# Will this change to a Trainium2 kernel pass its check?

The kernel runs 3 model parts in a row (falcon3, mt5d, qwen306) on the 8 cores of one Trainium2 chip. It is written with Tile and Bass and kept as a source tree under src/, which a build step joins into one file. The check builds it, runs it in the instruction-level simulator with the race detector on, and compares the outputs with a reference. The source before the change passes.

## The change

~~~diff
--- a/src/common/kernel.py
+++ b/src/common/kernel.py
@@ -22,5 +22,4 @@
         self.batch = [Batch(self, f"c{i}", line) for i, line in enumerate((self.A, self.A, self.G))]
         self.y0_all = nc.dram_tensor("y0_all", [256, 2048], BF16)
         self.y1_all = nc.dram_tensor("y1_all", [192, 768], BF16)
-        self.tail_all = nc.dram_tensor("tail_all", [256, 384], BF16)
 
--- a/src/falcon3/wo.py
+++ b/src/falcon3/wo.py
@@ -40,5 +40,5 @@
 def send_squares(k):
     k.x.gather(k.f.ssq_all[:], k.f.ssq[:], "R p f -> S (R p) f")
 def send_residual(k):
-    k.x.scatter(k.f.x1_own[:], k.f.x1b[:], "R p S f -> S p R f", block=True)
+    k.x.scatter(k.f.x1_own[:], k.f.x1b[:], "R p S f -> S p R f")
 
--- a/src/mt5d/attention.py
+++ b/src/mt5d/attention.py
@@ -2,6 +2,7 @@
 from src.common.arena import BF16
 from src.common.kernel import X
 from src.common.warm import warm
+from src.mt5d import out
 from src.mt5d.config import SCALE
 def scores(k, g):
     p = k.m
@@ -40,13 +41,11 @@
     p = k.m
     rows = p.rows
     turns = [turned(k, g, rows[g]) for g in range(3)]
-    b = k.bank[6]
-    for h in range(12):
+    def product(h, out):
         g, i = h // 4, h % 4
         k.P.wait(turns[g])
-        out = b[64 * (h % 2):64 * (h % 2) + 64, 32 * (h // 2):32 * (h // 2) + 32]
         for u in range(2):
             mm = k.pe.matmul(out, p.v_all[u][:, 64 * h:64 * h + 64], p.pT[g][:, u, 32 * i:32 * i + 32], start=u == 0, stop=u == 1, skip_group_check=True)
-    k.V.wait(k.P.up(mm))
-    p.mix_in = k.V.up(k.dve.tensor_copy(p.mix[:], b[:, 0:192].rearrange("p (i n) -> p i n", i=6)))
+        return mm
+    out.mix(k, (6, 0), product)
 
--- a/src/mt5d/cross.py
+++ b/src/mt5d/cross.py
@@ -2,7 +2,7 @@
 from src.common.arena import BF16
 from src.common.kernel import X
 from src.common.warm import warm
-from src.mt5d import memory
+from src.mt5d import memory, out
 from src.mt5d.config import SCALE
 def scores(k, g):
     p = k.m
@@ -23,15 +23,18 @@
     k.dve.reduce_max(m, b[0][:], X)
     ready = softmax.shift(k, m, SCALE, k.V.up(k.dve.reduce_max(m2, b[1][:, 0:128], X)), m2)
     softmax.exps(k, p.cp[g][:, 0:512], b[0][:], m, SCALE, r, ready)
-    return softmax.exps(k, p.cp[g][:, 512:640], b[1][:, 0:128], m, SCALE, r2, ready)
+    tails = p.cp[g][:, 512:640].rearrange("p (u b n) -> p b u n", u=2, b=4)
+    return softmax.exps(k, tails, b[1][:, 0:128].rearrange("p (b u n) -> p b u n", b=4, u=2), m, SCALE, r2, ready)
 def turned(k, g, rows, free):
     p = k.m
     b = k.bank[6 + g % 2].bitcast(BF16)
     k.P.wait(rows, free)
     for t in range(5):
-        full = k.pe.transpose(b[:, 128 * t:128 * t + 128], p.cp[g][:, 128 * t:128 * t + 128], k.c.ident[:])
+        k.pe.transpose(b[:, 128 * t:128 * t + 128], p.cp[g][:, 128 * t:128 * t + 128], k.c.ident[:])
+    for u in range(2):
+        full = k.pe.transpose(b[64 - 64 * u:128 - 64 * u, 640:768], p.cp[g][:, 512 + 64 * u:576 + 64 * u], k.c.ident[:])
     k.V.wait(k.P.up(full))
-    return k.V.up(k.dve.tensor_copy(p.cpT[g][:], b[:, 0:640].rearrange("p (t n) -> p t n", t=5)))
+    return k.V.up(k.dve.tensor_copy(p.cpT[g][:], b[:, 0:768].rearrange("p (t n) -> p t n", t=6)))
 def first(k):
     p = k.m
     full = [scores(k, g) for g in range(3)]
@@ -45,14 +48,12 @@
     turns = []
     for g in range(3):
         turns.append(turned(k, g, rows[g], turns[0] if g == 2 else None))
-    b = k.bank[0]
     k.P.wait(exp[0])
-    for h in range(12):
+    def product(h, out):
         g, i = h // 4, h % 4
         k.P.wait(turns[g])
-        out = b[64 * (h % 2):64 * (h % 2) + 64, 32 * (h // 2):32 * (h // 2) + 32]
-        for t in range(5):
-            mm = k.pe.matmul(out, memory.values(k, h, t), p.cpT[g][:, t, 32 * i:32 * i + 32], start=t == 0, stop=t == 4, skip_group_check=True)
-    k.A.wait(k.P.up(mm))
-    p.mix_in = k.A.up(k.act.copy(p.mix[:], b[:, 0:192].rearrange("p (i n) -> p i n", i=6)))
+        for n, (values, keys, t) in enumerate(memory.values(k, h)):
+            mm = k.pe.matmul(out, values, p.cpT[g][keys, t, 32 * i:32 * i + 32], start=n == 0, stop=n == 5, skip_group_check=True)
+        return mm
+    out.mix(k, (0, 1), product)
 
--- a/src/mt5d/load.py
+++ b/src/mt5d/load.py
@@ -19,8 +19,8 @@
         paired(k, "w" + n, "w_" + n, 3)
 def second(k):
     plain(k, "wo", "w_o", 3)
+def third(k):
     paired(k, "wcq", "w_cq", 3)
-def third(k):
     plain(k, "wco", "w_co", 3)
     paired(k, "gate", "w_gate")
     paired(k, "up", "w_up")
--- a/src/mt5d/memory.py
+++ b/src/mt5d/memory.py
@@ -31,16 +31,16 @@
     p = k.m
     k.x.gather(p.ck_all[:], p.ck[:].rearrange("p m n -> p (m n)"), "R p f -> S p R f")
     k.x.gather(p.cv_all[:], p.cv[:], "R p f -> S p R f")
-    k.x.gather(k.tail_all[:, :], p.cv2[:], "R p f -> S (R p) f")
-def tail(k):
-    p = k.m
-    k.sp.dma_start(out=p.cv_tail[:].rearrange("p (a f) -> p a f", a=2), in_=k.tail_all[:, :].rearrange("(a p) f -> p a f", a=2))
+    for u in range(2):
+        k.x.gather(p.cv_tail[u][:], p.cv2[16 * u:16 * u + 16, :], "R p f -> S (R p) f")
 def keys(k, h, lo, hi):
     m, i = h // 2, h % 2
     a, j = m // 3, m % 3
     return k.m.ck_all[64 * i:64 * i + 64, 4 * a:4 * a + 4, 160 * j + lo:160 * j + hi]
-def values(k, h, tile):
-    if tile == 4:
-        return k.m.cv_tail[:, 64 * h:64 * h + 64]
-    return k.m.cv_all[:, 4 * (h // 6) + tile, 64 * (h % 6):64 * (h % 6) + 64]
+def values(k, h):
+    a, j = h // 6, h % 6
+    dims = slice(64 * j, 64 * j + 64)
+    whole = [(k.m.cv_all[:, 4 * a + t, dims], slice(128), t) for t in range(4)]
+    rows = slice(64 * a, 64 * a + 64)
+    return whole + [(k.m.cv_tail[u][rows, dims], rows, 4 + (u ^ a)) for u in range(2)]
 
--- a/src/mt5d/out.py
+++ b/src/mt5d/out.py
@@ -1,9 +1,26 @@
 from src.common.kernel import ALU
-from src.common.products import columns
+from src.common.tokens import pairs
+def mix(k, banks, product):
+    p = k.m
+    p.mix_in = []
+    for half, (bank, line, copy) in enumerate(zip(banks, (k.A, k.V), (k.act.copy, k.dve.tensor_copy))):
+        b = k.bank[bank]
+        for h in range(6 * half, 6 * half + 6):
+            at = 32 * (h // 2 - 3 * half)
+            mm = product(h, b[64 * (h % 2):64 * (h % 2) + 64, at:at + 32])
+        line.wait(k.P.up(mm))
+        to = p.mix[:, 3 * half:3 * half + 3, :]
+        p.mix_in.append(line.up(copy(to, b[:, 0:96].rearrange("p (i n) -> p i n", i=3))))
 def add_to_x(k, name, bank):
     p = k.m
-    w = getattr(p, name)
-    k.P.wait(p.mix_in, *p.w_in[name])
-    k.V.wait(columns(k, k.bank[bank], w, p.mix, 6, 6, 32), p.x_in)
-    p.x_in = k.V.up(k.dve.tensor_tensor(p.x[:], k.bank[bank][:, 0:192].rearrange("p (i n) -> p i n", i=6), p.x[:], ALU.add))
+    w, b = getattr(p, name), k.bank[bank]
+    k.P.wait(*p.w_in[name])
+    for half in range(2):
+        k.P.wait(p.mix_in[half])
+        for i in range(6):
+            for j in range(3 * half, 3 * half + 3):
+                mm = k.pe.matmul(b[:, 32 * i:32 * i + 32], w[:, j, pairs(i)], p.mix[:, j, :], start=i == 0 and j == 0, stop=j == 5,
+                                 skip_group_check=True)
+    k.V.wait(k.P.up(mm), p.x_in)
+    p.x_in = k.V.up(k.dve.tensor_tensor(p.x[:], b[:, 0:192].rearrange("p (i n) -> p i n", i=6), p.x[:], ALU.add))
 
--- a/src/mt5d/plan.py
+++ b/src/mt5d/plan.py
@@ -16,7 +16,7 @@
         D = a.region("D")
         self.ck_all = D.take("m_ck_all", [128, 8, 480], BF16, (F_FFN, M_CROSS))
         self.cv_all = D.take("m_cv_all", [128, 8, 384], BF16, (F_FFN, M_CROSS))
-        self.cv_tail = D.take("m_cv_tail", [128, 768], BF16, (F_FFN, M_CROSS))
+        self.cv_tail = [D.take(f"m_cv_tail{u}", [128, 384], BF16, (F_FFN, M_CROSS)) for u in range(2)]
         A = a.region("A")
         for n, last in (("wq", M_QKV), ("wk", M_QKV), ("wv", M_QKV), ("wo", M_MID), ("wcq", M_MID)):
             setattr(self, n, A.take("m_" + n, [128, 6, 768], BF16, (F_FFN, last)))
@@ -48,7 +48,8 @@
         self.pT = [S.take(f"m_pT{i}", [96, 2, 128], BF16, (M_SELF, M_SELF)) for i in range(3)]
         S = a.region("S", 13, 8)
         self.cp = [S.take(f"m_cp{i}", [128, 640], BF16, (M_CROSS, M_CROSS)) for i in range(3)]
-        self.cpT = [S.take(f"m_cpT{i}", [128, 5, 128], BF16, (M_CROSS, M_CROSS)) for i in range(3)]
+        over_k = a.region("B0", 18)
+        self.cpT = [(over_k if i == 2 else S).take(f"m_cpT{i}", [128, 6, 128], BF16, (M_CROSS, M_CROSS)) for i in range(3)]
         E = a.region("E", 8, 8)
         self.hn = E.take("m_hn", [128, 6, 24], BF16, (M_CO, M_FFN))
         self.hid = E.take("m_hid", [128, 2, 192], BF16, (M_FFN, M_FFN))
--- a/src/schedule.py
+++ b/src/schedule.py
@@ -36,12 +36,11 @@
     with Section(k):
         memory.turn(k)
         memory.project(k)
-        warm(k, 4, 4)
     for t in range(2):
         with Section(k):
             if t == 0:
                 k.w.hold_sent(p.mix[1])
-                load.gate_up(k, 0)
+                load.gate_up(k, 0, "gate")
             wo.run(k, t)
         wo.send(k, t)
     with Section(k):
@@ -50,9 +49,9 @@
         warm(k, 4, 20)
     wo.send_squares(k)
     wo.send_residual(k)
-    memory.send(k)
     with Section(k):
         k.w.hold_sent(p.x1g[1])
+        load.gate_up(k, 0, "up")
         for group in (1, 2, 3):
             load.gate_up(k, group)
         load.down(k)
@@ -66,8 +65,8 @@
     with Section(k):
         k.w.hold_sent(k.f.part[0])
         m_load.first(k, "vq")
+        m_load.second(k)
         down.product(k, range(6, 13))
-    memory.tail(k)
     with Section(k):
         tables(k, LN_EXP)
         qkv.begin(k, reduce.add_up(k, 0, 4, k.V))
@@ -78,13 +77,15 @@
     with Section(k):
         qkv.keys_values(k, factor)
     qkv.send(k)
+    memory.send(k)
     with Section(k):
         k.w.hold_sent(p.k)
-        m_load.second(k)
         m_load.third(k)
         qkv.query(k, "wq", 4, factor)
         warm(k, 7, 6)
     with Section(k):
+        q_load.keys(k, 0, 8)
+        q_load.front(k)
         m_attention.first(k)
     with Section(k):
         m_attention.second(k)
@@ -95,23 +96,21 @@
         k.G.wait(p.q_in)
     down.send(k, 1)
     with Section(k):
-        q_load.keys(k, 0, 8)
         cross.first(k)
     with Section(k):
         cross.second(k)
-        out.add_to_x(k, "wco", 1)
+        out.add_to_x(k, "wco", 4)
         p.norm.begin(p.x[:], "mt5d_g_m", p.x_in)
         p.norm.scaled(k.bank[2], p.hn[:], (3, 3))
     k.x.gather(p.h_all[:], p.hn[:].rearrange("p i n -> p (i n)"), "R p f -> S p R f")
     with Section(k):
         tables(k, GELU)
         k.w.hold_sent(p.hn)
-        q_load.front(k)
-        q_load.values(k, 0, 1)
+        q_load.values(k, 0, 8)
         reduce.add_up(k, 1, 4, k.A)
         k.turner.run(k, 7, (5, 6, 7))
     with Section(k):
-        q_load.values(k, 1, 5)
+        q_load.rest(k)
         m_ffn.run(k)
     m_ffn.send(k)
 def qwen306(k):
@@ -126,9 +125,6 @@
         reduce.rows(k, (4, 6))
     reduce.send(k)
     with Section(k):
-        k.w.hold_sent(k.m.next)
-        q_load.values(k, 5, 8)
-        q_load.rest(k)
         q_qkv.take_x(k, 4)
         warm(k, 7, 4)
         q_qkv.turn(k, *q_qkv.project(k, 5))
@@ -170,8 +166,8 @@
     m.norm = Columns(k, m_config.TILES, m_config.COLS, m_config.DIM, m.sq, m.hg, m.r)
     q.norm = Columns(k, q_config.TILES, q_config.SEQ, q_config.DIM, q.sq, q.hg, q.r)
     k.turner = cache.Turner(k)
-    into = (*f.mix_all, f.x1_all, f.ssq_all, f.x1_own, *f.part_in, m.k_all, *m.v_all, m.ck_all, m.cv_all, m.h_all, m.part_in, m.next_in, q.sum1, q.sum2)
-    k.x = Exchange(k, 22, [t[:] for t in into] + [t[:, :] for t in (k.y0_all, k.y1_all, k.tail_all)])
+    into = (*f.mix_all, f.x1_all, f.ssq_all, f.x1_own, *f.part_in, m.k_all, *m.v_all, m.ck_all, m.cv_all, *m.cv_tail, m.h_all, m.part_in, m.next_in, q.sum1, q.sum2)
+    k.x = Exchange(k, 23, [t[:] for t in into] + [t[:, :] for t in (k.y0_all, k.y1_all)])
     with tc.manual_schedule():
         falcon3(k)
         mt5d(k)
~~~

## Review

The diff moves m_cpT2 into region B0 at offset 18 and replaces m_cv_tail by two tiles in region D, in src/mt5d/plan.py. Which other tiles of that file does the plan place in B0, D and S, at which offsets and for which phases?

~~~text
$ cat -n src/mt5d/plan.py | sed -n '1,75p'
1	from src.common.arena import BF16, F32
2	from src.common.stages import F_ATT, F_DOWN2, F_FFN, F_FFN2, F_FRONT, M_CO, M_CROSS, M_FFN, M_MID, M_OUT, M_QKV, M_SELF, Q_ATT, Q_QKV
3	class Plan:
4	    def __init__(self, a):
5	        self.w_in = {}
6	        D = a.region("D")
7	        early = (F_FRONT, F_ATT)
8	        self.mem = D.take("m_mem", [128, 2, 768], BF16, early)
9	        self.memT = D.take("m_memT", [128, 6, 160], BF16, early)
10	        self.wck = D.take("m_wck", [128, 6, 384], BF16, early)
11	        self.wcv = D.take("m_wcv", [128, 6, 384], BF16, early)
12	        X = a.region("X")
13	        self.ck = X.take("m_ck", [128, 3, 160], BF16, (F_ATT, F_FFN2))
14	        self.cv = X.take("m_cv", [128, 384], BF16, (F_ATT, F_FFN2))
15	        self.cv2 = X.take("m_cv2", [32, 384], BF16, (F_ATT, F_FFN2))
16	        D = a.region("D")
17	        self.ck_all = D.take("m_ck_all", [128, 8, 480], BF16, (F_FFN, M_CROSS))
18	        self.cv_all = D.take("m_cv_all", [128, 8, 384], BF16, (F_FFN, M_CROSS))
19	        self.cv_tail = D.take("m_cv_tail", [128, 768], BF16, (F_FFN, M_CROSS))
20	        A = a.region("A")
21	        for n, last in (("wq", M_QKV), ("wk", M_QKV), ("wv", M_QKV), ("wo", M_MID), ("wcq", M_MID)):
22	            setattr(self, n, A.take("m_" + n, [128, 6, 768], BF16, (F_FFN, last)))
23	        B = a.region("B0")
24	        self.wco = B.take("m_wco", [128, 6, 768], BF16, (F_FFN2, M_CO))
25	        self.gate = B.take("m_gate", [128, 6, 256], BF16, (F_FFN2, M_FFN))
26	        self.up = B.take("m_up", [128, 6, 256], BF16, (F_FFN2, M_FFN))
27	        self.down = B.take("m_down", [128, 2, 768], BF16, (F_FFN2, M_FFN))
28	        self.k_all = B.take("m_k_all", [128, 8, 144], BF16, (M_QKV, M_SELF))
29	        self.v_all = [B.take(f"m_v_all{u}", [96, 768], BF16, (M_QKV, M_SELF)) for u in range(2)]
30	        self.h_all = B.take("m_h_all", [128, 8, 144], BF16, (M_CO, M_FFN))
31	        self.part_in = B.take("m_part_in", [128, 8, 144], BF16, (M_FFN, Q_ATT))
32	        self.next_in = B.take("m_next_in", [128, 8, 96], BF16, (M_FFN, Q_QKV))
33	        S = a.region("S", 4, 4)
34	        live = (F_DOWN2, Q_ATT)
35	        self.x = S.take("m_x", [128, 6, 32], F32, live)
36	        self.h = S.take("m_h", [128, 6, 32], BF16, live)
37	        self.hg = S.take("m_hg", [128, 6, 32], F32, live)
38	        self.sq = S.take("m_sq", [128, 6, 32], BF16, live)
39	        self.r = S.take("m_r", [128, 32], F32, live)
40	        self.q = S.take("m_q", [128, 6, 32], BF16, live)
41	        self.mix = S.take("m_mix", [128, 6, 32], BF16, live)
42	        self.mask = S.take("m_mask", [128, 192], BF16, live)
43	        self.small = S.take("m_small", [128, 16], F32, live)
44	        S = a.region("S", 13, 8)
45	        self.k = S.take("m_k", [128, 6, 24], BF16, (M_QKV, M_SELF))
46	        self.v = S.take("m_v", [32, 768], BF16, (M_QKV, M_SELF))
47	        self.p = [S.take(f"m_p{i}", [128, 192], BF16, (M_SELF, M_SELF)) for i in range(3)]
48	        self.pT = [S.take(f"m_pT{i}", [96, 2, 128], BF16, (M_SELF, M_SELF)) for i in range(3)]
49	        S = a.region("S", 13, 8)
50	        self.cp = [S.take(f"m_cp{i}", [128, 640], BF16, (M_CROSS, M_CROSS)) for i in range(3)]
51	        self.cpT = [S.take(f"m_cpT{i}", [128, 5, 128], BF16, (M_CROSS, M_CROSS)) for i in range(3)]
52	        E = a.region("E", 8, 8)
53	        self.hn = E.take("m_hn", [128, 6, 24], BF16, (M_CO, M_FFN))
54	        self.hid = E.take("m_hid", [128, 2, 192], BF16, (M_FFN, M_FFN))
55	        self.g = [E.take(f"m_g{i}", [128, 192], F32, (M_FFN, M_FFN)) for i in range(2)]
56	        self.part = E.take("m_part", [128, 8, 6, 24], BF16, (M_FFN, Q_ATT))
57	        self.next = E.take("m_next", [128, 6, 16], BF16, (M_FFN, Q_ATT))
58	        self.y1T = E.take("m_y1T", [128, 6, 24], BF16, (M_OUT, Q_ATT))
59	        self.y1r = E.take("m_y1r", [24, 768], BF16, (M_OUT, Q_ATT))
~~~

B0 has m_k_all (M_QKV to M_SELF) after 18432 bytes of wco, gate, up and down, so m_cpT2 overlays it; m_ck, m_cv and m_cv2 lie in X until F_FFN2, while memory.send moves behind qkv.send. Which plans place tiles in X, D, A, B0, and how are the stages ordered?

~~~text
$ grep -rnE 'region\(|"[A-Z]0?": |def region|def take|^[FMQ]_[A-Z0-9_, ]+ =|\("m_mem"|X\.take|D\.take|A\.take|range\([0-9]+\)$' src
src/qwen306/plan.py:6:        B = a.region("B1")
src/qwen306/plan.py:9:        self.kT = a.region("C", 16).take("q_kT", [128, 16, 512], BF16, (M_SELF, Q_ATT))
src/qwen306/plan.py:10:        C = a.region("C")
src/qwen306/plan.py:13:        self.sum1 = a.region("X").take("q_sum1", [128, 8, 128], BF16, (M_CO, Q_OUT))
src/qwen306/plan.py:14:        self.sum2 = a.region("B0", 29.5).take("q_sum2", [128, 8, 128], BF16, (M_CO, Q_OUT))
src/qwen306/plan.py:15:        A = a.region("A")
src/qwen306/plan.py:17:        self.wq = A.take("q_wq", [128, 8, 256], BF16, late)
src/qwen306/plan.py:18:        self.wk = A.take("q_wk", [128, 8, 128], BF16, late)
src/qwen306/plan.py:19:        self.wv = A.take("q_wv", [128, 8, 128], BF16, late)
src/qwen306/plan.py:20:        self.wo = A.take("q_wo", [128, 2, 1024], BF16, late)
src/qwen306/plan.py:21:        self.down = A.take("q_down", [128, 3, 1024], BF16, late)
src/qwen306/plan.py:22:        E = a.region("E", 0, 8)
src/qwen306/plan.py:46:        S = a.region("S", 8, 5)
src/qwen306/qkv.py:4:def take_x(k, bank):
src/common/stages.py:1:F_FRONT, F_ATT, F_WO, F_WO2, F_FFN, F_FFN2, F_DOWN, F_DOWN2 = range(8)
src/common/stages.py:2:M_QKV, M_SELF, M_MID, M_CROSS, M_CO, M_FFN, M_OUT = range(8, 15)
src/common/stages.py:3:Q_QKV, Q_ATT, Q_WO, Q_FFN, Q_OUT = range(15, 20)
src/common/arena.py:3:REGIONS = {"K": 7, "A": 48, "B0": 32, "B1": 32, "C": 32, "D": 15, "E": 18, "S": 21, "X": 2.5}
src/common/arena.py:29:    def region(self, name, at=0.0, size=None):
src/common/arena.py:38:    def take(self, name, shape, dtype, live):
src/common/consts.py:18:        region = k.arena.region("K")
src/mt5d/plan.py:6:        D = a.region("D")
src/mt5d/plan.py:8:        self.mem = D.take("m_mem", [128, 2, 768], BF16, early)
src/mt5d/plan.py:9:        self.memT = D.take("m_memT", [128, 6, 160], BF16, early)
src/mt5d/plan.py:10:        self.wck = D.take("m_wck", [128, 6, 384], BF16, early)
src/mt5d/plan.py:11:        self.wcv = D.take("m_wcv", [128, 6, 384], BF16, early)
src/mt5d/plan.py:12:        X = a.region("X")
src/mt5d/plan.py:13:        self.ck = X.take("m_ck", [128, 3, 160], BF16, (F_ATT, F_FFN2))
src/mt5d/plan.py:14:        self.cv = X.take("m_cv", [128, 384], BF16, (F_ATT, F_FFN2))
src/mt5d/plan.py:15:        self.cv2 = X.take("m_cv2", [32, 384], BF16, (F_ATT, F_FFN2))
src/mt5d/plan.py:16:        D = a.region("D")
src/mt5d/plan.py:17:        self.ck_all = D.take("m_ck_all", [128, 8, 480], BF16, (F_FFN, M_CROSS))
src/mt5d/plan.py:18:        self.cv_all = D.take("m_cv_all", [128, 8, 384], BF16, (F_FFN, M_CROSS))
src/mt5d/plan.py:19:        self.cv_tail = D.take("m_cv_tail", [128, 768], BF16, (F_FFN, M_CROSS))
src/mt5d/plan.py:20:        A = a.region("A")
src/mt5d/plan.py:22:            setattr(self, n, A.take("m_" + n, [128, 6, 768], BF16, (F_FFN, last)))
src/mt5d/plan.py:23:        B = a.region("B0")
src/mt5d/plan.py:33:        S = a.region("S", 4, 4)
src/mt5d/plan.py:44:        S = a.region("S", 13, 8)
src/mt5d/plan.py:49:        S = a.region("S", 13, 8)
(60 lines in all)
~~~

X holds m_ck, m_cv, m_cv2 and then q_sum1 from M_CO; A holds the Qwen tiles q_wq to q_down over the mT5 weights. Which phases and offsets do the Qwen tiles in A, B1 and C have?

~~~text
$ cat -n src/qwen306/plan.py | sed -n '1,50p'
1	from src.common.arena import BF16, F32
2	from src.common.stages import F_FFN2, M_CO, M_SELF, Q_ATT, Q_FFN, Q_OUT, Q_QKV
3	class Plan:
4	    def __init__(self, a):
5	        self.w_in = {}
6	        B = a.region("B1")
7	        self.v_past = B.take("q_v_past", [128, 16, 4, 128], BF16, (F_FFN2 + 1, Q_ATT))
8	        self.k_rows = B.take("q_k_rows", [128, 16, 4, 128], BF16, (F_FFN2 + 1, Q_QKV))
9	        self.kT = a.region("C", 16).take("q_kT", [128, 16, 512], BF16, (M_SELF, Q_ATT))
10	        C = a.region("C")
11	        self.gate = C.take("q_gate", [128, 8, 384], BF16, (M_SELF, Q_FFN))
12	        self.up = C.take("q_up", [128, 8, 384], BF16, (M_SELF, Q_FFN))
13	        self.sum1 = a.region("X").take("q_sum1", [128, 8, 128], BF16, (M_CO, Q_OUT))
14	        self.sum2 = a.region("B0", 29.5).take("q_sum2", [128, 8, 128], BF16, (M_CO, Q_OUT))
15	        A = a.region("A")
16	        late = (M_SELF, Q_OUT)
17	        self.wq = A.take("q_wq", [128, 8, 256], BF16, late)
18	        self.wk = A.take("q_wk", [128, 8, 128], BF16, late)
19	        self.wv = A.take("q_wv", [128, 8, 128], BF16, late)
20	        self.wo = A.take("q_wo", [128, 2, 1024], BF16, late)
21	        self.down = A.take("q_down", [128, 3, 1024], BF16, late)
22	        E = a.region("E", 0, 8)
23	        live = (M_CO, Q_OUT)
24	        self.qpad = E.take("q_qpad", [128, 16, 32], BF16, live)
25	        self.qrow = E.take("q_qrow", [128, 4, 32], BF16, live)
26	        self.x = E.take("q_x", [128, 8, 16], F32, live)
27	        self.x0 = E.take("q_x0", [128, 8, 16], BF16, live)
28	        self.h = E.take("q_h", [128, 8, 16], BF16, live)
29	        self.hg = E.take("q_hg", [128, 8, 16], F32, live)
30	        self.sq = E.take("q_sq", [128, 8, 16], BF16, live)
31	        self.r = E.take("q_r", [128, 16], F32, live)
32	        self.col = E.take("q_col", [16, 1], F32, live)
33	        self.u, self.usq, self.ur, self.t = (E.take("q_" + n, [128, 48], F32, live) for n in ("u", "usq", "ur", "t"))
34	        self.q = E.take("q_q", [128, 16, 2], BF16, live)
35	        self.k = E.take("q_k", [128, 16], BF16, live)
36	        self.v = E.take("q_v", [16, 128], BF16, live)
37	        self.s2 = E.take("q_s2", [128, 16], F32, live)
38	        self.small = E.take("q_small", [128, 8], F32, live)
39	        self.p = E.take("q_p", [128, 528], BF16, live)
40	        self.pT = E.take("q_pT", [128, 5, 32], BF16, live)
41	        self.mix = E.take("q_mix", [128, 2, 16], BF16, live)
42	        self.part = [E.take(f"q_part{i}", [128, 128], BF16, live) for i in range(2)]
43	        self.g = E.take("q_g", [128, 2, 48], F32, live)
44	        self.act = E.take("q_act", [128, 48], F32, live)
45	        self.hid = E.take("q_hid", [128, 3, 16], BF16, live)
46	        S = a.region("S", 8, 5)
47	        self.y2T = S.take("q_y2T", [128, 8, 16], BF16, (Q_FFN, Q_OUT))
48	        self.y2r = S.take("q_y2r", [16, 1024], BF16, (Q_FFN, Q_OUT))
~~~

The diff moves loads and sends of src/schedule.py, and the stage list has just shown the phase order F, M, Q. In which order do the sections, sends, loads and holds stand before the change, and which of them follow m_attention and cross?

~~~text
$ cat -n src/schedule.py | sed -n '24,103p'
24	        load.qkv(k)
25	        m_load.memory(k)
26	        load.wo(k)
27	        k.c.make_rest(k)
28	        front.run(k, attention.start)
29	        front.own_x(k)
30	        warm(k, 7, 2)
31	        attention.first(k)
32	    attention.send(k, 0)
33	    with Section(k):
34	        attention.second(k)
35	    attention.send(k, 1)
36	    with Section(k):
37	        memory.turn(k)
38	        memory.project(k)
39	        warm(k, 4, 4)
40	    for t in range(2):
41	        with Section(k):
42	            if t == 0:
43	                k.w.hold_sent(p.mix[1])
44	                load.gate_up(k, 0)
45	            wo.run(k, t)
46	        wo.send(k, t)
47	    with Section(k):
48	        wo.squares(k)
49	        wo.residual(k)
50	        warm(k, 4, 20)
51	    wo.send_squares(k)
52	    wo.send_residual(k)
53	    memory.send(k)
54	    with Section(k):
55	        k.w.hold_sent(p.x1g[1])
56	        for group in (1, 2, 3):
57	            load.gate_up(k, group)
58	        load.down(k)
59	        m_load.first(k, "k")
60	        ffn.run(k, lambda: tables(k, SILU))
61	        down.first(k)
62	        down.product(k, (4, 5))
63	    down.send(k, 0)
64	def mt5d(k):
65	    p = k.m
66	    with Section(k):
67	        k.w.hold_sent(k.f.part[0])
68	        m_load.first(k, "vq")
69	        down.product(k, range(6, 13))
70	    memory.tail(k)
71	    with Section(k):
72	        tables(k, LN_EXP)
73	        qkv.begin(k, reduce.add_up(k, 0, 4, k.V))
74	        qkv.mask(k)
75	        down.product(k, (13,))
76	        factor = p.norm.factors(k.bank[5], p.small[0:32, 15:16])
77	        down.product(k, (14, 15))
78	    with Section(k):
79	        qkv.keys_values(k, factor)
80	    qkv.send(k)
81	    with Section(k):
82	        k.w.hold_sent(p.k)
83	        m_load.second(k)
84	        m_load.third(k)
85	        qkv.query(k, "wq", 4, factor)
86	        warm(k, 7, 6)
87	    with Section(k):
88	        m_attention.first(k)
89	    with Section(k):
90	        m_attention.second(k)
91	        out.add_to_x(k, "wo", 7)
92	        p.norm.begin(p.x[:], "mt5d_g_c", p.x_in, p.h)
93	        warm(k, 2, 3)
94	        qkv.query(k, "wcq", 1, sums=0)
95	        k.G.wait(p.q_in)
96	    down.send(k, 1)
97	    with Section(k):
98	        q_load.keys(k, 0, 8)
99	        cross.first(k)
100	    with Section(k):
101	        cross.second(k)
102	        out.add_to_x(k, "wco", 1)
103	        p.norm.begin(p.x[:], "mt5d_g_m", p.x_in)
~~~

Schedule: keys moves from line 98 to before m_attention.first, front joins it, and m_wq and m_wk (M_QKV) end under q_wq to q_down from M_SELF in A. Which tiles and which hold or wait stand in the functions keys, front, values and rest that the schedule calls as q_load?

~~~text
$ grep -rnE '.*' src/qwen306/load.py
1:def paired(k, name, source):
2:    dst = getattr(k.q, name)
3:    src = k.ins["qwen306_" + source].rearrange("(c p m) n -> p c (m n)", p=128, m=2)
4:    k.q.w_in[name] = [k.w.load(dst, dst[:].rearrange("p (c m) n -> p c (m n)", m=2), src)]
5:def plain(k, name, source):
6:    dst = getattr(k.q, name)
7:    k.q.w_in[name] = [k.w.load(dst, dst[:], k.ins["qwen306_" + source].rearrange("(k p) n -> p k n", p=128))]
8:def past(k, name, source, lo, hi):
9:    dst = getattr(k.q, name)
10:    src = k.ins[source].rearrange("b o (p t) d -> p (b o) (t d)", p=128)
11:    for h in range(lo, hi):
12:        mark = k.w.load(dst, dst[:, 2 * h:2 * h + 2].rearrange("p b t d -> p b (t d)"), src[:, 2 * h:2 * h + 2, :])
13:        k.q.w_in.setdefault(name, []).append(mark)
14:def keys(k, lo, hi):
15:    past(k, "k_rows", "qwen306_k_past", lo, hi)
16:def front(k):
17:    for n in ("wq", "wk", "wv"):
18:        paired(k, n, "w_" + n[1:])
19:def values(k, lo, hi):
20:    past(k, "v_past", "qwen306_v_past", lo, hi)
21:def rest(k):
22:    plain(k, "wo", "w_o")
23:    paired(k, "gate", "w_gate")
24:    paired(k, "up", "w_up")
25:    plain(k, "down", "w_down")
~~~

That look into the Qwen loads leaves their writes to be placed in time. The schedule uses k.w.hold_sent before loads. Which file holds hold_sent and the loader class behind k.w?

~~~text
$ grep -rnE 'hold|class |k\.w = |self\.w = |\.G\.wait|G\.up' src
src/schedule.py:43:                k.w.hold_sent(p.mix[1])
src/schedule.py:55:        k.w.hold_sent(p.x1g[1])
src/schedule.py:67:        k.w.hold_sent(k.f.part[0])
src/schedule.py:82:        k.w.hold_sent(p.k)
src/schedule.py:95:        k.G.wait(p.q_in)
src/schedule.py:108:        k.w.hold_sent(p.hn)
src/schedule.py:123:        p.zeroed = k.G.up(k.pool.memset(p.qpad[:], 0.0))
src/schedule.py:129:        k.w.hold_sent(k.m.next)
src/qwen306/plan.py:3:class Plan:
src/qwen306/cache.py:2:class Turner:
src/qwen306/qkv.py:12:    k.G.wait(all_)
src/qwen306/qkv.py:13:    p.x_in = k.G.up(k.pool.tensor_copy(p.x[:], p.x0[:]))
src/common/arena.py:11:class Arena:
src/common/arena.py:35:class Region:
src/common/lines.py:1:class Counter:
src/common/lines.py:13:class Line(Counter):
src/common/lines.py:32:class Engine:
src/common/lines.py:44:class Section:
src/common/stream.py:3:class Stream:
src/common/stream.py:19:    def hold(self, *marks):
src/common/stream.py:21:    def hold_sent(self, tensor):
src/common/stream.py:25:    def hold_for(self, *tensors):
src/common/stream.py:29:class Batch:
src/common/consts.py:16:class Consts:
src/common/consts.py:70:            k.G.wait(self.iotas)
src/common/exchange.py:10:class Exchange:
src/common/norms.py:15:class Columns:
src/common/kernel.py:10:class Kernel:
src/common/kernel.py:21:        self.w = Stream(self)
src/mt5d/plan.py:3:class Plan:
src/mt5d/qkv.py:7:    k.G.wait(y0)
src/mt5d/qkv.py:8:    p.x_in = k.G.up(k.pool.tensor_copy(p.x[:], src))
src/build.py:43:class Module:
src/build.py:112:            self.edit(n.lineno, line.index(n.name.encode(), line.index(b"class " if isinstance(n, ast.ClassDef) else b"def ", n.col_offset) + 4), n.name, self.prefix + n.name)
src/falcon3/plan.py:4:class Plan:
src/falcon3/wo.py:32:    k.G.wait(p.x1_in)
src/falcon3/wo.py:37:    k.G.up(last)
~~~

Front loads q_wq, q_wk and q_wv (A bytes 0 to 8191, inside m_wq), and the third grep pointed to hold and hold_sent in class Stream of src/common/stream.py. What must finish before a load into an overlaid tile starts?

~~~text
$ cat -n src/common/stream.py | sed -n '1,60p'
1	from src.common.lines import Counter
2	DEPTH = 6
3	class Stream:
4	    def __init__(self, k):
5	        self.k, self.line = k, k.S
6	        self.slots = [Counter(k, f"w{i}") for i in range(DEPTH)]
7	        self.depth, self.marks, self.held = 4, [], []
8	    def load(self, tensor, dst, src):
9	        slot = self.slots[len(self.marks) % DEPTH]
10	        self.line.wait((slot, slot.n))
11	        if len(self.marks) >= self.depth:
12	            self.line.wait(self.marks[-self.depth])
13	        mark = slot.up(self.line.eng.dma_start(out=dst, in_=src), 16, self.line)
14	        self.marks.append(mark)
15	        for touched in ((tensor.name, True), *self.held):
16	            self.k.section.touch(mark, *touched)
17	        self.held = []
18	        return mark
19	    def hold(self, *marks):
20	        self.line.wait(*marks)
21	    def hold_sent(self, tensor):
22	        sp = self.line.eng
23	        sp.clobber_nop([sp.lower_ap(tensor[:])])
24	        self.held.append((tensor.name, True))
25	    def hold_for(self, *tensors):
26	        sp = self.line.eng
27	        sp.keepalive_nop([sp.lower_ap(t[:]) for t in tensors])
28	        self.held += [(t.name, False) for t in tensors]
29	class Batch:
30	    def __init__(self, k, name, line):
31	        self.k, self.count, self.tensors, self.line = k, Counter(k, name), set(), line
32	    def load(self, tensor, dst, src):
33	        self.count.up(self.line.eng.dma_start(out=dst, in_=src), 16, self.line)
34	        self.tensors.add(tensor.name)
35	    def close(self):
36	        mark = (self.count, self.count.n)
37	        for name in self.tensors:
38	            self.k.section.touch(mark, name, True)
39	        return mark
~~~

Stream.load waits for its slot and the load four before it on line S, and then calls section.touch; hold_sent issues a clobber_nop for the sent tensor. The third grep put class Section at src/common/lines.py:44. What does a Section add at entry and exit between engines and for overlaid tiles?

~~~text
$ cat -n src/common/lines.py | sed -n '1,80p'
1	class Counter:
2	    def __init__(self, k, name):
3	        self.k, self.sem, self.n, self.base, self.clocks = k, k.tc.alloc_semaphore(name), 0, 0, {}
4	        k.counters.append(self)
5	    def up(self, ins, by=1, line=None):
6	        ins.then_inc(self.sem, by)
7	        self.n += by
8	        self.clocks[self.n] = dict(line.seen)
9	        return self, self.n
10	def implies(mark, other):
11	    (who, n), (c, m) = mark, other
12	    return n >= m if who is c else who.clocks[n].get(c, 0) >= m
13	class Line(Counter):
14	    def __init__(self, k, eng, name):
15	        super().__init__(k, name)
16	        self.eng, self.seen, self.name, self.open = eng, {}, name, set()
17	    def up(self, ins):
18	        mark = super().up(ins, 1, self)
19	        for touched in self.open:
20	            self.k.section.touch(mark, *touched)
21	        self.open = set()
22	        return mark
23	    def wait(self, *marks):
24	        for m in marks:
25	            if m is None:
26	                continue
27	            who, n = m
28	            if n > who.base and n > self.seen.get(who, 0):
29	                self.eng.wait_ge(who.sem, n - who.base)
30	                for c, v in (*who.clocks[n].items(), (who, n)):
31	                    self.seen[c] = max(v, self.seen.get(c, 0))
32	class Engine:
33	    def __init__(self, line):
34	        self.line = line
35	    def __getattr__(self, name):
36	        method, line = getattr(self.line.eng, name), self.line
37	        def call(*args, **kw):
38	            named = (("out" if i == 0 else "", a) for i, a in enumerate(args))
39	            for key, a in (*named, *kw.items()):
40	                if hasattr(a, "tensor"):
41	                    line.open.add((a.tensor.name, key in ("out", "accum_out")))
42	            return method(*args, **kw)
43	        return call
44	class Section:
45	    def __init__(self, k):
46	        self.k, self.done, self.last = k, {}, {}
47	    def __enter__(self):
48	        for c in self.k.counters:
49	            c.base = c.n
50	        self.body = self.k.tc.tile_critical(done=self.done)
51	        self.body.__enter__()
52	        self.k.section = self
53	        return self
54	    def touch(self, mark, name, writes):
55	        who, n = mark
56	        self.last.setdefault((name, writes), {})[who] = n
57	    def marks(self, name):
58	        found = dict(self.last.get((name, True), {}))
59	        if not (found and name in self.k.arena.constants):
60	            for who, n in self.last.get((name, False), {}).items():
61	                found[who] = max(n, found.get(who, 0))
62	        found = list(found.items())
63	        return [m for m in found if not any(implies(o, m) for o in found if o is not m)]
64	    def __exit__(self, *exc):
65	        if exc[0] is None:
66	            for c in self.k.counters:
67	                if c.n > c.base:
68	                    self.done[c.sem, c.n - c.base] = []
69	                assert not getattr(c, "open", None), f"{c.name}: no mark behind the uses of {c.open}"
70	            for name in dict.fromkeys(name for name, _ in self.last):
71	                for who, n in self.marks(name):
72	                    self.done.setdefault((who.sem, n - who.base), []).append(self.k.arena.tensors[name][:])
73	        self.k.section = None
74	        return self.body.__exit__(*exc)
~~~

Section leaves order between sections to tile_critical, from the uses each mark records; inside one, waits are explicit. Open: bytes shared in X, D, B0 and A, banks 0, 1 and 4, the Exchange, gate_up's arguments. Which banks and P waits in src/mt5d decide the new mix banks, and where is m_wq read?

~~~text
$ grep -rnE 'k\.bank|exps?\[|exps? =|exp\.append|P\.wait|getattr|rows\[|rows =|rows\.append|wq"' src/mt5d
src/mt5d/reduce.py:6:    b = k.bank[banks[0]]
src/mt5d/reduce.py:9:    b = k.bank[banks[1]].bitcast(BF16)
src/mt5d/reduce.py:10:    k.P.wait(total)
src/mt5d/cross.py:9:    b = (k.bank[2 * g], k.bank[2 * g + 1])
src/mt5d/cross.py:10:    k.P.wait(p.q_in)
src/mt5d/cross.py:20:    b = (k.bank[2 * g], k.bank[2 * g + 1])
src/mt5d/cross.py:29:    b = k.bank[6 + g % 2].bitcast(BF16)
src/mt5d/cross.py:30:    k.P.wait(rows, free)
src/mt5d/cross.py:38:    p.exps = [exps(k, g, full[g]) for g in range(3)]
src/mt5d/cross.py:42:    exp = p.exps
src/mt5d/cross.py:43:    rows = [softmax.divide(k, p.cp[g][:], p.small[:, 4 * g + 1:4 * g + 2], exp[g], p.small[:, 4 * g + 3:4 * g + 4], k.A if g == 1 else None)
src/mt5d/cross.py:47:        turns.append(turned(k, g, rows[g], turns[0] if g == 2 else None))
src/mt5d/cross.py:48:    b = k.bank[0]
src/mt5d/cross.py:49:    k.P.wait(exp[0])
src/mt5d/cross.py:52:        k.P.wait(turns[g])
src/mt5d/plan.py:21:        for n, last in (("wq", M_QKV), ("wk", M_QKV), ("wv", M_QKV), ("wo", M_MID), ("wcq", M_MID)):
src/mt5d/memory.py:6:    k.P.wait(*p.w_in["mem"])
src/mt5d/memory.py:8:        b = k.bank[bank].bitcast(BF16)
src/mt5d/memory.py:15:    k.P.wait(*p.memT_in, *p.w_in["wck"])
src/mt5d/memory.py:16:    b = k.bank[6]
src/mt5d/memory.py:23:    k.P.wait(*p.w_in["wcv"])
src/mt5d/memory.py:25:        b = k.bank[bank]
src/mt5d/attention.py:8:    b = k.bank[g]
src/mt5d/attention.py:9:    k.P.wait(p.q_in)
src/mt5d/attention.py:18:    rows = k.bank[g][:, 0:192]
src/mt5d/attention.py:26:    b = k.bank[3 + g].bitcast(BF16)
src/mt5d/attention.py:27:    k.P.wait(rows)
src/mt5d/attention.py:37:    p.rows = [softmax.divide(k, p.p[g][:], p.small[:, 2 * g + 1:2 * g + 2], done[g]) for g in range(3)]
src/mt5d/attention.py:41:    rows = p.rows
src/mt5d/attention.py:42:    turns = [turned(k, g, rows[g]) for g in range(3)]
src/mt5d/attention.py:43:    b = k.bank[6]
src/mt5d/attention.py:46:        k.P.wait(turns[g])
src/mt5d/ffn.py:5:    b = (k.bank[2 * m], k.bank[2 * m + 1])
src/mt5d/ffn.py:6:    k.P.wait(*p.w_in["gate"], *p.w_in["up"], *p.w_in["down"])
src/mt5d/ffn.py:20:        b = k.bank[4 + u]
src/mt5d/ffn.py:23:                k.P.wait(ready[j])
src/mt5d/load.py:2:    dst = getattr(k.m, name)
src/mt5d/load.py:7:    dst = getattr(k.m, name)
src/mt5d/load.py:10:    k.m.w_in[name] = [k.w.load(dst, rows[:, n * i:n * i + n], src[:, n * i:n * i + n]) for i in range(pieces)]
src/mt5d/qkv.py:15:    b = k.bank[bank][:, 0:192].rearrange("p (i n) -> p i n", i=6)[:, :, 0:n]
(52 lines in all)
~~~

Attention scores use banks 0 to 2, its transposes 3 to 5, mix 6 and 0, while cross scores use 0 to 5 and P waits on exp[0] before bank 0; where m_wq is read was not shown. src/common/exchange.py:10 holds Exchange: what do block, the count and the list of targets mean there?

~~~text
$ cat -n src/common/exchange.py | sed -n '1,80p'
1	from concourse import mybir
2	from concourse.libnrt import ArmIdentity, get_dma_mask_from_physical
3	ARMS = 128
4	def core_of(arm, rank):
5	    first = int(arm) - int(arm) % 8
6	    chip = [ArmIdentity(first + q, n=ARMS) for q in range(8)]
7	    return next(a.pa for a in chip if a.logical % 8 == rank)
8	def route(arm, source, target):
9	    return get_dma_mask_from_physical(core_of(arm, source).phys, core_of(arm, target).phys)
10	class Exchange:
11	    def __init__(self, k, sems, shared):
12	        self.tc = k.tc
13	        self.block = k.tc.collective(replica_groups=[list(range(8))], sems=sems, shared_outs=shared)
14	        self.cc = self.block.__enter__()
15	        self.free = list(self.cc.sems)
16	    def send(self, dst, src, block, **pattern):
17	        sem = self.free.pop(0)
18	        inc = self.cc.remote_dma_broadcast_einops(dst, src, remote_sem=sem, **pattern)
19	        self.cc.wait_inc(sem, inc, acquire=[dst], block_collective=block)
20	    def gather(self, dst, src, pattern, block=False):
21	        self.send(dst, src, block, repeat=pattern)
22	    def scatter(self, dst, src, pattern, block=False):
23	        self.send(dst, src, block, rearrange=pattern)
24	    def to_first(self, dst, slot, src):
25	        sem = self.free.pop(0)
26	        for arm in self.tc.SwitchCoreId([mybir.EngineType.Pool], n=ARMS):
27	            rank, target = arm.logical % 8, core_of(arm, 0)
28	            self.cc.remote_dma(slot(rank), src, remote_sem=sem, pid=target.pnc, routing_id=target.rid,
29	                               dma_engine_mask=route(arm, rank, 0))
30	            if rank == 0:
31	                self.cc.wait_inc(sem, sum(route(arm, r, 0).bit_count() for r in range(8)), acquire=[dst])
32	    def close(self):
33	        self.block.__exit__(None, None, None)
~~~

Exchange pops one semaphore per send and passes block as block_collective, so 23 fits one gather more; each wait acquires its target. The residual loses that block. Which sends of src still block, does gate_up take a third argument, which other tiles lie in X or stay live in F_DOWN, and who reads m_wq?

~~~text
$ grep -rnE 'block=True|def gate_up|part == |"X"|X\.take|f_part_in|\.(gather|scatter)\(|take\(.*(F_DOWN|F_FFN2|M_QKV)[^+]*\)$|getattr\(p|F_.* = range|f_.*x1_own' src
src/schedule.py:105:    k.x.gather(p.h_all[:], p.hn[:].rearrange("p i n -> p (i n)"), "R p f -> S p R f")
src/qwen306/plan.py:13:        self.sum1 = a.region("X").take("q_sum1", [128, 8, 128], BF16, (M_CO, Q_OUT))
src/qwen306/ffn.py:10:    k.x.gather(dst[:], src[:], "R p f -> S p R f")
src/common/stages.py:1:F_FRONT, F_ATT, F_WO, F_WO2, F_FFN, F_FFN2, F_DOWN, F_DOWN2 = range(8)
src/common/arena.py:3:REGIONS = {"K": 7, "A": 48, "B0": 32, "B1": 32, "C": 32, "D": 15, "E": 18, "S": 21, "X": 2.5}
src/mt5d/plan.py:12:        X = a.region("X")
src/mt5d/plan.py:13:        self.ck = X.take("m_ck", [128, 3, 160], BF16, (F_ATT, F_FFN2))
src/mt5d/plan.py:14:        self.cv = X.take("m_cv", [128, 384], BF16, (F_ATT, F_FFN2))
src/mt5d/plan.py:15:        self.cv2 = X.take("m_cv2", [32, 384], BF16, (F_ATT, F_FFN2))
src/mt5d/plan.py:24:        self.wco = B.take("m_wco", [128, 6, 768], BF16, (F_FFN2, M_CO))
src/mt5d/plan.py:25:        self.gate = B.take("m_gate", [128, 6, 256], BF16, (F_FFN2, M_FFN))
src/mt5d/plan.py:26:        self.up = B.take("m_up", [128, 6, 256], BF16, (F_FFN2, M_FFN))
src/mt5d/plan.py:27:        self.down = B.take("m_down", [128, 2, 768], BF16, (F_FFN2, M_FFN))
src/mt5d/plan.py:28:        self.k_all = B.take("m_k_all", [128, 8, 144], BF16, (M_QKV, M_SELF))
src/mt5d/plan.py:45:        self.k = S.take("m_k", [128, 6, 24], BF16, (M_QKV, M_SELF))
src/mt5d/plan.py:46:        self.v = S.take("m_v", [32, 768], BF16, (M_QKV, M_SELF))
src/mt5d/memory.py:32:    k.x.gather(p.ck_all[:], p.ck[:].rearrange("p m n -> p (m n)"), "R p f -> S p R f")
src/mt5d/memory.py:33:    k.x.gather(p.cv_all[:], p.cv[:], "R p f -> S p R f")
src/mt5d/memory.py:34:    k.x.gather(k.tail_all[:, :], p.cv2[:], "R p f -> S (R p) f")
src/mt5d/ffn.py:38:    k.x.gather(p.next_in[:], p.next[:].rearrange("p i n -> p (i n)"), "R p f -> S p R f")
src/mt5d/ffn.py:39:    k.x.scatter(p.part_in[:], p.part[:].rearrange("p s i n -> p s (i n)"), "R p S f -> S p R f")
src/mt5d/qkv.py:36:    k.x.gather(p.k_all[:], p.k[:].rearrange("p i n -> p (i n)"), "R p f -> S p R f")
src/mt5d/qkv.py:38:        k.x.gather(p.v_all[u][:], p.v[12 * u:12 * u + 12, :], "R p f -> S (R p) f")
src/mt5d/qkv.py:41:    w = getattr(p, name)
src/mt5d/out.py:5:    w = getattr(p, name)
src/falcon3/down.py:34:    k.x.scatter(k.f.part_in[i][:], k.f.part[i][:], "R p S f -> S p R f")
src/falcon3/front.py:60:    w = getattr(p, "w" + name)
src/falcon3/plan.py:15:        self.down = a.region("C").take("f_down", [128, 8, 2048], BF16, (F_FRONT, M_QKV))
src/falcon3/plan.py:18:        self.x1_all = E.take("f_x1_all", [128, 2, 8, 256], BF16, (F_WO, F_FFN2))
src/falcon3/plan.py:19:        self.x1_own = E.take("f_x1_own", [128, 8, 64], BF16, (F_WO2, M_SELF))
src/falcon3/plan.py:22:        self.part_in = [E.take(f"f_part_in{i}", [128, 8, n], BF16, (F_DOWN, M_SELF)) for i, n in enumerate((192, 320))]
src/falcon3/plan.py:30:        self.rbc = S.take("f_rbc", [128, 256], F32, (F_FRONT, F_FFN2))
src/falcon3/plan.py:48:        self.hid = a.region("S", 0).take("f_hid", [128, 8, 256], BF16, (F_FFN, M_QKV))
src/falcon3/plan.py:52:        self.y0T = Y.take("f_y0T", [128, 16, 32], BF16, (F_DOWN, M_SELF))
src/falcon3/plan.py:53:        self.y0r = Y.take("f_y0r", [32, 2048], BF16, (F_DOWN, M_SELF))
src/falcon3/attention.py:51:    k.x.gather(k.f.mix_all[t][:], k.f.mix[t][:], "R p f -> S p R f")
src/falcon3/ffn.py:16:def gate_up(k, m, group, which=(0, 1)):
src/falcon3/load.py:15:                w = getattr(p, "w" + n)
src/falcon3/load.py:31:def gate_up(k, group, which="gate up"):
src/falcon3/load.py:34:        w = getattr(p, n)[group]
(43 lines in all)
~~~

X shows mT5's sources and q_sum1 alone among printed lines, gate_up takes which, and getattr at src/mt5d/qkv.py:41 picks a weight by name. Unblocked down.send writes f_part_in in E. Where do x1b and the E tiles lie, and how does src/falcon3 record and await a gate loaded apart from its up?

~~~text
$ grep -rnE 'region\("E"|E\.take|x1b|which|split\(|w_in|setdefault|block=|x1g = |Y = |ssq.*take|p\.mix = |self\.mix' src/falcon3
src/falcon3/front.py:61:    k.P.wait(p.w_in[name][h])
src/falcon3/front.py:70:    k.P.wait(p.w_in["v"][h])
src/falcon3/plan.py:3:EARLY = (F_FRONT, F_FRONT)
src/falcon3/plan.py:16:        E = a.region("E")
src/falcon3/plan.py:17:        self.mix_all = [E.take(f"f_mix_all{t}", [128, 8, 256], BF16, (F_ATT, F_WO2)) for t in range(2)]
src/falcon3/plan.py:18:        self.x1_all = E.take("f_x1_all", [128, 2, 8, 256], BF16, (F_WO, F_FFN2))
src/falcon3/plan.py:19:        self.x1_own = E.take("f_x1_own", [128, 8, 64], BF16, (F_WO2, M_SELF))
src/falcon3/plan.py:20:        self.ssq_all = E.take("f_ssq_all", [8, 256], F32, (F_WO, F_FFN))
src/falcon3/plan.py:21:        E = a.region("E", 0)
src/falcon3/plan.py:22:        self.part_in = [E.take(f"f_part_in{i}", [128, 8, n], BF16, (F_DOWN, M_SELF)) for i, n in enumerate((192, 320))]
src/falcon3/plan.py:23:        E = a.region("E", 8)
src/falcon3/plan.py:24:        self.part = [E.take(f"f_part{i}", [128, 8, n], BF16, (F_DOWN, M_SELF)) for i, n in enumerate((192, 320))]
src/falcon3/plan.py:25:        self.junk = a.region("E", 8).take("f_junk", [128, 2048], BF16, EARLY)
src/falcon3/plan.py:28:        self.mix = [S.take(f"f_mix{t}", [128, 256], BF16, (F_ATT, F_WO2)) for t in range(2)]
src/falcon3/plan.py:40:        self.x1g = [W.take(f"f_x1g{t}", [128, 256], BF16, (F_WO, F_FFN)) for t in range(2)]
src/falcon3/plan.py:42:        self.x1b = W.take("f_x1b", [128, 8, 64], BF16, (F_WO, F_FFN))
src/falcon3/plan.py:43:        self.ssq = W.take("f_ssq", [1, 256], F32, (F_WO, F_FFN))
src/falcon3/plan.py:51:        Y = a.region("S", 8, 5)
src/falcon3/ffn.py:16:def gate_up(k, m, group, which=(0, 1)):
src/falcon3/ffn.py:18:    for i in which:
src/falcon3/load.py:11:    p.w_in = {"q": [], "k": [], "v": []}
src/falcon3/load.py:17:                p.w_in[n].append(k.w.load(w, w[:, 8 * h:8 * h + 8, :], src[:, 8 * h:8 * h + 8, :]))
src/falcon3/load.py:31:def gate_up(k, group, which="gate up"):
src/falcon3/load.py:33:    for n in which.split():
src/falcon3/load.py:35:        p.ffn_in.setdefault(group, []).append(k.w.load(w, *paired(k, w[:], "falcon3_w_" + n, 2 * group, 2 * group + 2)))
src/falcon3/wo.py:31:    dst = p.x1b[:].rearrange("p s (m n) -> p m s n", m=2)
src/falcon3/wo.py:43:    k.x.scatter(k.f.x1_own[:], k.f.x1b[:], "R p S f -> S p R f", block=True)
~~~

The E lines answer where part_in lies: over f_mix_all (live to F_WO2), not over f_x1b in W; src/falcon3/load.py:35 appends gate and up to one list per group. The wait on that list, the accumulation flag and the libraries' ordering were not shown. Does the changed kernel pass its check?

## Verdict

1. The change moves the memory gathers behind qkv.send, splits cv_tail and mix, brings loads forward and drops block on the residual.
2. Memory: m_cpT2 takes 1536 bytes over m_k_all (2304 bytes, M_SELF) in B0, src/mt5d/plan.py:28. m_ck, m_cv and m_cv2 leave F_FFN2 on paper, but the other X tile printed is q_sum1, from M_CO.
3. Loads: q_wq, q_wk and q_wv overlay m_wq in A. Stream.load has no explicit wait for it; the query stands in the preceding section (src/schedule.py:81-85), so tile_critical likely orders them. Its library code was not read: open, small.
4. Block: part_in covers f_mix_all. A sender's part likely depends on every peer's x1, sent after wo.run; the D gathers follow qkv.send and likely depend on every peer's part. The bodies were not read: open, the heaviest risk.
5. Banks: self mix uses 6 and 0, cross mix 0 and 1; wco moves to bank 4, whose scores precede turns[2] through rows (src/mt5d/cross.py:42-47).
6. Tail: the values in cv_tail[u] at rows 64a meet cpT slot 4 when u equals a, else 5; the transposes place them so.
7. One start flag in add_to_x needs clearing by whole bank; unread, likely so. Name shadowing of out in the build is also open. On balance it passes.

Forecast: passes.

## The check

~~~text
tile_stack_falcon3_mt5d_qwen306.py: 41 modules, 1683 lines
Relative error of output 0 in the simulator: 4.502e-03
Relative error of output 1 in the simulator: 7.207e-03
Relative error of output 2 in the simulator: 7.350e-03
1 passed
~~~

## What the pass rests on

The kernel passed with the residual unblocked and the gathers behind qkv.send. The order that replaced the block is the candidate, and the docstring of wait_inc in lib/concourse/tile.py is the next place to read. At which lines of that file are block_collective and wait_inc described?

~~~text
$ grep -rnE 'block_collective|def wait_inc|def collective' lib/concourse/tile.py
(library or docs, not printed)
~~~

The look pointed to wait_inc at lines 727 to 806 of lib/concourse/tile.py, with a comment on waits that Pool executes at 716. Which later instructions does a wait without block_collective hold, and what does a blocking one hold besides?

~~~text
$ cat -n lib/concourse/tile.py | sed -n '727,806p'
(library or docs, not printed)
~~~

By that docstring, a wait on one of the collective's own semaphores without block runs nothing itself, while a blocking one keeps back this collective's later sends until the count is reached. So the gathers' place likely decides. Do wo.run, wo.squares and wo.residual take anything from peers that would still order a gather behind each peer's memory.project?

~~~text
$ cat -n src/falcon3/wo.py | sed -n '1,44p'
1	from src.common.kernel import ACT, ALU
2	from src.common.tokens import pairs
3	SPREAD = ((0, 0, 120, 0, 0, 24), (0, 120, 8, 5, 0, 8), (1, 0, 16, 5, 8, 16), (1, 16, 48, 6, 0, 24), (1, 64, 64, 0, 24, 8))
4	def run(k, t):
5	    p, c = k.f, k.c
6	    b = k.bank[t]
7	    for m in range(2):
8	        for j in range(16):
9	            mm = k.pe.matmul(b[:, 128 * m:128 * m + 128], p.wo[:, j, pairs(m)], p.mix_all[t][:, j // 2, 128 * (j % 2):128 * (j % 2) + 128],
10	                             start=j == 0 and m == 0, stop=j == 15, skip_group_check=True)
11	    half = slice(128 * t, 128 * t + 128)
12	    k.V.wait(k.P.up(mm))
13	    p.x1_in = k.V.up(k.dve.tensor_tensor(p.x1f[t][:], b[:, 0:256].rearrange("p (m n) -> p m n", m=2), p.x_ownT[:, :, half], ALU.add))
14	    gain = c.col("falcon3_g_m").rearrange("p r m -> p (r m)").unsqueeze(2).to_broadcast([128, 2, 128])
15	    k.V.wait(p.x1_in)
16	    gained = k.V.up(k.dve.tensor_tensor(p.x1g[t][:].rearrange("p (m n) -> p m n", m=2), p.x1f[t][:], gain, ALU.mult))
17	    k.A.wait(p.x1_in)
18	    p.sq_in = k.A.up(k.act.activation(p.sq[t][:], p.x1f[t][:].rearrange("p m n -> p (m n)"), ACT.Square))
19	def squares(k):
20	    p = k.f
21	    b = k.bank[2]
22	    k.P.wait(p.sq_in)
23	    for t in range(2):
24	        for m in range(2):
25	            mm = k.pe.matmul(b[0:1, 128 * t:128 * t + 128], k.c.ones[:, 0:1], p.sq[t][:, 128 * m:128 * m + 128],
26	                             start=t == 0 and m == 0, stop=m == 1, skip_group_check=True)
27	    k.A.wait(k.P.up(mm))
28	    k.A.up(k.act.copy(p.ssq[:], b[0:1, 0:256]))
29	def residual(k):
30	    p = k.f
31	    dst = p.x1b[:].rearrange("p s (m n) -> p m s n", m=2)
32	    k.G.wait(p.x1_in)
33	    for t, lo, n, s, at, w in SPREAD:
34	        for m in range(2):
35	            src = p.x1f[t][:, m, lo:lo + n].rearrange("p (s n) -> p s n", n=w)
36	            last = k.pool.tensor_copy(dst[:, m, s:s + n // w, at:at + w], src)
37	    k.G.up(last)
38	def send(k, t):
39	    k.x.gather(k.f.x1_all[:, t], k.f.x1g[t][:], "R p f -> S p R f")
40	def send_squares(k):
41	    k.x.gather(k.f.ssq_all[:], k.f.ssq[:], "R p f -> S (R p) f")
42	def send_residual(k):
43	    k.x.scatter(k.f.x1_own[:], k.f.x1b[:], "R p S f -> S p R f")
~~~

That look at wo.py settles what x1 depends on before the sends. The other side is the reader in D at a slow peer: which tiles of D does src/mt5d/memory.py read in turn and project, and on which engine?

~~~text
$ cat -n src/mt5d/memory.py | sed -n '1,46p'
1	from src.common.arena import BF16
2	from src.common.tokens import pairs
3	def turn(k):
4	    p, c = k.m, k.c
5	    p.memT_in = []
6	    k.P.wait(*p.w_in["mem"])
7	    for t, n, bank, line, copy in ((0, 128, 7, k.V, k.dve.tensor_copy), (1, 32, 6, k.A, k.act.copy)):
8	        b = k.bank[bank].bitcast(BF16)
9	        for j in range(6):
10	            full = k.pe.transpose(b[:, n * j:n * j + n], p.mem[0:n, t, pairs(j)], c.ident[0:n, 0:n])
11	        line.wait(k.P.up(full))
12	        p.memT_in.append(line.up(copy(p.memT[:, :, 128 * t:128 * t + n], b[:, 0:6 * n].rearrange("p (j n) -> p j n", j=6))))
13	def project(k):
14	    p = k.m
15	    k.P.wait(*p.memT_in, *p.w_in["wck"])
16	    b = k.bank[6]
17	    for m in range(3):
18	        for j in range(6):
19	            mm = k.pe.matmul(b[:, 160 * m:160 * m + 160], p.wck[:, j, 128 * m:128 * m + 128], p.memT[:, j, :],
20	                             start=m == 0 and j == 0, stop=j == 5, skip_group_check=True)
21	    k.V.wait(k.P.up(mm))
22	    k.V.up(k.dve.tensor_copy(p.ck[:], b[:, 0:480].rearrange("p (m n) -> p m n", m=3)))
23	    k.P.wait(*p.w_in["wcv"])
24	    for t, n, dst, bank in ((0, 128, p.cv, 7), (1, 32, p.cv2, 5)):
25	        b = k.bank[bank]
26	        for j in range(6):
27	            mm = k.pe.matmul(b[0:n, 0:384], p.memT[:, j, 128 * t:128 * t + n], p.wcv[:, j, :], start=j == 0, stop=j == 5)
28	        k.A.wait(k.P.up(mm))
29	        k.A.up(k.act.copy(dst[:], b[0:n, 0:384]))
30	def send(k):
31	    p = k.m
32	    k.x.gather(p.ck_all[:], p.ck[:].rearrange("p m n -> p (m n)"), "R p f -> S p R f")
33	    k.x.gather(p.cv_all[:], p.cv[:], "R p f -> S p R f")
34	    for u in range(2):
35	        k.x.gather(p.cv_tail[u][:], p.cv2[16 * u:16 * u + 16, :], "R p f -> S (R p) f")
36	def keys(k, h, lo, hi):
37	    m, i = h // 2, h % 2
38	    a, j = m // 3, m % 3
39	    return k.m.ck_all[64 * i:64 * i + 64, 4 * a:4 * a + 4, 160 * j + lo:160 * j + hi]
40	def values(k, h):
41	    a, j = h // 6, h % 6
42	    dims = slice(64 * j, 64 * j + 64)
43	    whole = [(k.m.cv_all[:, 4 * a + t, dims], slice(128), t) for t in range(4)]
44	    rows = slice(64 * a, 64 * a + 64)
45	    return whole + [(k.m.cv_tail[u][rows, dims], rows, 4 + (u ^ a)) for u in range(2)]
~~~

The two files answer both questions: wo.run needs peers only through mix_all, while PE reads m_mem, m_memT, m_wck and m_wcv of D in turn and project, which the schedule places after the sends of mix. Does moving the gathers back behind the unblocked residual let them reach D too early?

The place of memory.send behind qkv.send likely replaces the block on the residual. There the gathers follow keys computed from every core's first down part, which a peer likely sends after its memory.project. Directly behind the unblocked residual, a core depends on peers only through mix_all, which they send before memory.turn. Its writes into m_ck_all and m_cv_all at a peer should then be unordered with that peer's PE reads of m_mem, m_memT, m_wck and m_wcv, which share D. The race detector should report this.

~~~diff
--- a/src/schedule.py
+++ b/src/schedule.py
@@ -49,6 +49,7 @@
         warm(k, 4, 20)
     wo.send_squares(k)
     wo.send_residual(k)
+    memory.send(k)
     with Section(k):
         k.w.hold_sent(p.x1g[1])
         load.gate_up(k, 0, "up")
@@ -77,7 +78,6 @@
     with Section(k):
         qkv.keys_values(k, factor)
     qkv.send(k)
-    memory.send(k)
     with Section(k):
         k.w.hold_sent(p.k)
         m_load.third(k)
~~~

Data race: the build should succeed, and the run should stop with RaceCondition between a peer's remote write of m_ck_all or m_cv_all in D and a PE read or a load of m_mem, m_memT, m_wck or m_wcv.

~~~text
tile_stack_falcon3_mt5d_qwen306.py: 41 modules, 1683 lines
E   concourse.bass_interp.WorkerRaceCondition: Worker process crashed during simulation: 1 (exit code 1), 2 (exit code 1), 3 (exit code 1), 4 (exit code 1), 5 (exit code 1), 6 (exit code 1), 7 (exit code 1), 8 (exit code 1)
E   Worker 1 raised bass_rust.RaceCondition: Multi-core race on timed_kernel/m_ck_all_177: prior op issued by core 0, current op issued by core 4 (detected on core 0)
E   WRITE(timed_kernel/m_ck_all_177) without proper synchronization with prior op READ(timed_kernel/m_memT_171) which is core 0 PE instruction #191, but this WRITE is only synchronized with core 0 PE instructions through #164.
E   Prior Instruction I-724 :  PE Matmult out=[dt.float32@bank6_set+320:[[512, 128], [1, 160]]] in=[dt.bfloat16@timed_kernel/m_memT_171_set+320:[[960, 128], [1, 160]], dt.bfloat16@timed_kernel/m_wck_172_set+1024:[[2304, 128], [1, 128]]] start_tensor_calc=False stop_tensor_calc=False tile_size=(128, 128) tile_position=(0, 0)  layer=timed_kernel
E   Current Instruction I-893 :  PL RemoteDMABroadcastHostgenTriggerAnt wait:S[DMAHOSTGEN3_88]>=16 out=[dt.bfloat16@timed_kernel/m_ck_all_177_set:[[3840, 128], [1, 3840]]] in=[dt.bfloat16@timed_kernel/m_ck_174_set:[[480, 128], [1, 480]]] contiguous_bytes=960 remote_sem=121 remote_sem_name=collective_6_88 local_sem_update=SyncUpdate(sync_type='semaphore', id=141, ant_name='DMAHOSTGEN3_88', update_mode='sem-add-imm', update_value=16, update_reg=None) src_stride_d=0 src_stride_i=262144 src_stride_j=0 dst_stride_s=960 dst_stride_i=262144 dst_stride_j=0 dim_i=128 dim_j=1 dst_shared=False cce=0 cce_dtype=0 replica_group_size=8 port_peer_only=False  layer=timed_kernel
E   Prior READ AP: PhysicalAccessPattern(ap=[[960, 128], [1, 160]], offset=320, dtype=dt.bfloat16, dynamic_ap_info=None, memref='timed_kernel/m_memT_171', memsetref='timed_kernel/m_memT_171_set', shape_register=None, bass_ap=None)
E   Current WRITE AP: PhysicalAccessPattern(ap=[[3840, 128], [1, 480]], offset=1920, dtype=dt.bfloat16, dynamic_ap_info=None, memref='timed_kernel/m_ck_all_177', memsetref='timed_kernel/m_ck_all_177_set', shape_register=None, bass_ap=None)
E   Shadow view of prior READ:370
E   Shadow view of current WRITE:593
E   Prior Instruction Traceback:
E     File "test_sim_stack_falcon3_mt5d_qwen306.py", line 1161, in test_tile_stack_falcon3_mt5d_qwen306
E       _rtest()
E     File "test_sim_stack_falcon3_mt5d_qwen306.py", line 867, in test_tile_stack_falcon3_mt5d_qwen306
E       _ret = tile_stack_falcon3_mt5d_qwen306_kernel(tc, ins, outs)
E     File "src/main.py:6, in tile_stack_falcon3_mt5d_qwen306_kernel
E       schedule__run(tc, ins, outs)
E     File "src/schedule.py:172, in schedule__run
E       schedule__falcon3(k)
E     File "src/schedule.py:38, in schedule__falcon3
E       mt5d_memory__project(k)
E     File "src/mt5d/memory.py:19, in mt5d_memory__project
E       mm = k.pe.matmul(b[:, 160 * m:160 * m + 160], p.wck[:, j, 128 * m:128 * m + 128], p.memT[:, j, :],
E     File "src/common/lines.py:42, in call
E       return method(*args, **kw)
E   Current Instruction Traceback:
E     File "test_sim_stack_falcon3_mt5d_qwen306.py", line 1161, in test_tile_stack_falcon3_mt5d_qwen306
E       _rtest()
E     File "test_sim_stack_falcon3_mt5d_qwen306.py", line 867, in test_tile_stack_falcon3_mt5d_qwen306
E       _ret = tile_stack_falcon3_mt5d_qwen306_kernel(tc, ins, outs)
E     File "src/main.py:6, in tile_stack_falcon3_mt5d_qwen306_kernel
E       schedule__run(tc, ins, outs)
E     File "src/schedule.py:172, in schedule__run
E       schedule__falcon3(k)
E     File "src/schedule.py:52, in schedule__falcon3
E       mt5d_memory__send(k)
E     File "src/mt5d/memory.py:32, in mt5d_memory__send
E       k.x.gather(p.ck_all[:], p.ck[:].rearrange("p m n -> p (m n)"), "R p f -> S p R f")
E     File "src/common/exchange.py:21, in gather
E       self.send(dst, src, block, repeat=pattern)
E     File "src/common/exchange.py:18, in send
...
E       trigger = self.tc.nc.gpsimd.remote_dma_broadcast_einops(
E     File "concourse/bass.py", line 830, in remote_dma_broadcast_einops
E   (The other workers' errors are in this exception's `raised`, and on stderr.)
1 failed
~~~

## Why

In src/schedule.py the change moves memory.send, whose gathers write m_ck_all and m_cv_all at every peer, behind qkv.send, while src/falcon3/wo.py drops block=True from the residual. With memory.send alone put back directly behind the unblocked residual, the run ended in RaceCondition: core 4's write of m_ck_all was unordered with core 0's PE read of m_memT in project (src/mt5d/memory.py:19). Both tiles lie in region D. So, with the residual unblocked, the later place bears the order; that it does so through each peer's down part is likely, but the runs do not isolate it. Nor do they isolate the split mix, m_cpT2 or the moved loads. The memory gathers held directly behind the blocked residual, and behind qkv.send with the residual unblocked; directly behind the unblocked residual the run failed.

Read before the verdict: src/mt5d/plan.py:1-75, src/qwen306/plan.py:1-50, src/schedule.py:24-103, src/common/stream.py:1-60, src/common/lines.py:1-80, src/common/exchange.py:1-80.
